# Will this change to a Trainium2 kernel pass its check?

The kernel runs 3 model parts in a row (electra, cnx2, lstm) on the 8 cores of one Trainium2 chip. It is written with Tile and Bass and kept as a source tree under src/, which a build step joins into one file. The check builds it, runs it in the instruction-level simulator with the race detector on, and compares the outputs with a reference. The source before the change passes.

## The change

~~~diff
--- a/src/lstm/chunks.py
+++ b/src/lstm/chunks.py
@@ -12,7 +12,7 @@
         return self.rows == BATCH
     def tile(self, kit, name):
         return kit.tile(f"{name}{self.q}")
-CHUNKS = [Chunk(q, first, steps) for q, (first, steps) in enumerate(((0, 4), (4, 4), (8, 2), (10, 1), (11, 1)))]
-LANDING = (0, 1, 0, 2, 1)
+CHUNKS = [Chunk(q, first, steps) for q, (first, steps) in enumerate(((0, 4), (4, 4), (8, 3), (11, 1)))]
+LANDING = (0, 1, 0, 2)
 PIECES = sorted({c.piece for c in CHUNKS})
 
--- a/src/lstm/leave.py
+++ b/src/lstm/leave.py
@@ -7,9 +7,11 @@
 def total(kit, psum, ex, c):
     nc, parts, y2 = kit.nc, c.parts(kit), c.tile(kit, "y2_")
     ps = psum.tile([P, 512], F32, name="y2_ps", tag="one")
+    out = ps[0 : c.rows, 0:CELLS]
+    nc.tensor.matmul(out, lhsT=kit.tile(f"pick{c.piece}")[:], rhs=kit.norm8[:, 2, :], start=True, stop=False)
     for r in range(8):
-        nc.tensor.matmul(ps[0 : c.rows, 0:CELLS], lhsT=tables.columns_of(kit, c.piece, r), rhs=parts[:, r * CELLS : (r + 1) * CELLS], start=r == 0, stop=r == 7)
-    nc.vector.tensor_tensor(y2[:], ps[0 : c.rows, 0:CELLS], c.tile(kit, "base")[:], ALU.add)
+        nc.tensor.matmul(out, lhsT=tables.columns_of(kit, c.piece, r), rhs=parts[:, r * CELLS : (r + 1) * CELLS], start=False, stop=r == 7)
+    nc.vector.tensor_tensor(y2[:], out, c.tile(kit, "o_in")[:], ALU.add)
     ex.gather((landing(kit, c), y2[:], "R (g i) c -> S (R i) (g c)", dict(i=c.piece)))
 def store(kit, c):
     kit.store(kit.outs[2][c.start : c.start + c.rows, :], landing(kit, c))
--- a/src/lstm/mlp.py
+++ b/src/lstm/mlp.py
@@ -9,18 +9,16 @@
         for k in range(K):
             nc.tensor.matmul(out, lhsT=kit.w_mup[:, k, m * P : (m + 1) * P], rhs=h[:, :, k, :], start=k == 0, stop=k == K - 1)
         nc.scalar.activation(hid[:, m, :], ps[:, 0 : c.rows], ACT.Relu, bias=kit.l_col("b_mup", m), scale=1.0)
-def down(kit, psum, ex, c):
-    (narrow if c.narrow else wide)(kit, psum, ex, c)
-def wide(kit, psum, ex, c):
+def down(kit, psum, ex, c, n):
     nc, hid, part = kit.nc, c.tile(kit, "m_hid"), c.tile(kit, "part_out")
-    for n in range(DIM // WIDTH):
-        ps = psum.tile([P, 512], F32, name="mdown_ps", tag="one")
-        for k in range(KH):
-            nc.tensor.matmul(ps[0 : c.rows, :], lhsT=hid[:, k, :], rhs=kit.w_mdown[:, k, n * WIDTH : (n + 1) * WIDTH], start=k == 0, stop=k == KH - 1)
-        copy = nc.vector.tensor_copy if n % 2 else nc.scalar.copy
-        copy(part[0 : c.rows, n * WIDTH : (n + 1) * WIDTH], ps[0 : c.rows, :])
-    ex.scatter((c.parts(kit), part[0 : c.rows, :], "R (S i) c -> S (R i) c", dict(i=c.piece)))
-def narrow(kit, psum, ex, c):
+    ps = psum.tile([P, 512], F32, name="mdown_ps", tag="one")
+    for k in range(KH):
+        nc.tensor.matmul(ps[0 : c.rows, :], lhsT=hid[:, k, :], rhs=kit.w_mdown[:, k, n * WIDTH : (n + 1) * WIDTH], start=k == 0, stop=k == KH - 1)
+    copy = nc.vector.tensor_copy if n % 2 else nc.scalar.copy
+    copy(part[0 : c.rows, n * WIDTH : (n + 1) * WIDTH], ps[0 : c.rows, :])
+    if n == THIRDS - 1:
+        ex.scatter((c.parts(kit), part[0 : c.rows, :], "R (S i) c -> S (R i) c", dict(i=c.piece)))
+def down_at_once(kit, psum, ex, c):
     nc, hid, part = kit.nc, c.tile(kit, "m_hid"), c.tile(kit, "part_out")
     rows, half = slice(0, THIRDS * BATCH), WIDTH // 2
     for i in range(2):
--- a/src/lstm/norm.py
+++ b/src/lstm/norm.py
@@ -16,7 +16,6 @@
     mid, h = tile("n_mid", CELLS), c.tile(kit, "normed")[:]
     nc.vector.scalar_tensor_tensor(mid, v[:], both[:, 0:1], vectors[:, 0, :], ALU.subtract, ALU.mult)
     nc.vector.scalar_tensor_tensor(h, mid, var, vectors[:, 1, :], ALU.mult, ALU.add)
-    nc.vector.tensor_tensor(c.tile(kit, "base")[:], v[:], vectors[:, 2, :], ALU.add)
 def turned(kit, psum, ex, c):
     nc, n, h, out = kit.nc, c.rows, c.tile(kit, "normed"), c.tile(kit, "hT_out")
     ident = kit.ident[0:n, 0:n]
--- a/src/lstm/pipeline.py
+++ b/src/lstm/pipeline.py
@@ -5,12 +5,12 @@
 GAPS = {
     0: [("fill", 1, 0), ("load", 0)], 1: [("fill", 1, 1), ("load", 1)], 2: [("fill", 2, 0), ("load", 2)], 3: [("fill", 2, 1), ("load", 3)],
     4: [("project", 0), ("load", 4)], 5: [("fill", 3, 0), ("norm", 0), ("load", 5)], 6: [("turn", 0), ("fill", 3, 1), ("load", 6)],
-    7: [("up", 0), ("old", 1, 0)], 8: [("project", 1), ("old", 1, 1)], 9: [("down", 0), ("norm", 1), ("old", 0, 0)],
-    10: [("turn", 1), ("project", 2), ("total", 0), ("old", 0, 1)], 11: [("up", 1), ("project", 3), ("norm", 2)],
+    7: [("up", 0), ("old", 1, 0)], 8: [("project", 1), ("down", 0, 0), ("old", 1, 1)], 9: [("down", 0, 1), ("norm", 1), ("old", 0, 0)],
+    10: [("turn", 1), ("down", 0, 2), ("old", 0, 1)], 11: [("project", 2), ("up", 1)],
 }
 TAIL = [
-    ("turn", 2), ("down", 1), ("norm", 3), ("project", 4), ("store", 0), ("turn", 3), ("up", 2), ("total", 1), ("norm", 4), ("down", 2), ("up", 3),
-    ("down", 3), ("store", 1), ("turn", 4), ("total", 2), ("total", 3), ("store", 2), ("up", 4), ("down", 4), ("total", 4), ("store", 3), ("store", 4),
+    ("norm", 2), ("project", 3), ("down", 1, 0), ("turn", 2), ("down", 1, 1), ("norm", 3), ("down", 1, 2), ("turn", 3), ("up", 2), ("total", 0), ("store", 0),
+    ("down", 2, 0), ("down", 2, 1), ("down", 2, 2), ("up", 3), ("down", 3), ("total", 1), ("store", 1), ("total", 2), ("total", 3), ("store", 2), ("store", 3),
 ]
 class Pipeline:
     def __init__(self, kit, work, psum, ex, stream):
@@ -36,8 +36,8 @@
         norm.turned(self.kit, self.psum, self.ex, CHUNKS[q])
     def up(self, q):
         mlp.up(self.kit, self.psum, CHUNKS[q])
-    def down(self, q):
-        mlp.down(self.kit, self.psum, self.ex, CHUNKS[q])
+    def down(self, q, *third):
+        (mlp.down if third else mlp.down_at_once)(self.kit, self.psum, self.ex, CHUNKS[q], *third)
     def total(self, q):
         leave.total(self.kit, self.psum, self.ex, CHUNKS[q])
     def store(self, q):
--- a/src/lstm/plan.py
+++ b/src/lstm/plan.py
@@ -18,12 +18,12 @@
         Buffer("l_b_o", [1, CELLS], BF, "start", "tail"),
         Buffer("w_mup", [P, K, HID], BF, "enter", "tail"),
         Buffer("w_mdown", [P, KH, DIM], BF, "enter", "tail"),
-        Buffer("norm8", [8, 3, CELLS], BF, "start", "conv1"),
+        Buffer("norm8", [8, 3, CELLS], BF, "start", "tail"),
     ]
     for n in PIECES:
         out += [
-            Buffer(f"pick{n}", [8, 8 * n], BF, "conv1", "conv1"),
-            Buffer(f"vectors{n}", [8 * n, 3, CELLS], BF, "conv1", "tail"),
+            Buffer(f"pick{n}", [8, 8 * n], BF, "conv1", "tail"),
+            Buffer(f"vectors{n}", [8 * n, 2, CELLS], BF, "conv1", "tail"),
             Buffer(f"spread{n}", [8 * n, 15 * n], BF, "conv1", "tail"),
             Buffer(f"mean{n}", [8 * n, 8 * n], F32, "conv1", "tail"),
         ]
@@ -35,7 +35,6 @@
             Buffer(f"o_out{q}", [P, CELLS], F32, "steps", "tail"),
             Buffer(f"normed{q}", [c.rows, CELLS], BF, "steps", "tail"),
             Buffer(f"o_in{q}", [c.rows, CELLS], F32, "start", "tail"),
-            Buffer(f"base{q}", [c.rows, CELLS], F32, "steps", "tail"),
             Buffer(f"y2_{q}", [c.rows, CELLS], BF, "steps", "tail"),
             Buffer(f"hT_out{q}", [P, K, c.piece], BF, "steps", "tail"),
             Buffer(f"hT_in{q}", [P, 8, K, c.piece], BF, "start", "tail"),
--- a/src/lstm/project.py
+++ b/src/lstm/project.py
@@ -1,32 +1,20 @@
-from src.common.kit import ALU, F32, P
+from src.common.kit import F32, P
 from src.lstm.config import BATCH, CELLS, K, THIRDS, state_column
 def run(kit, psum, ex, c):
-    (narrow if c.narrow else wide)(kit, psum, ex, c)
-def state(kit, step, k):
-    col = state_column(k)
-    return kit.trail[:, step, col : col + BATCH]
-def wide(kit, psum, ex, c):
-    out = c.tile(kit, "o_out")[0 : c.rows, :]
+    nc, out, x = kit.nc, c.tile(kit, "o_out"), c.tile(kit, "x_cols")
     ps = psum.tile([P, 512], F32, name="proj_ps", tag="one")
-    rows = [ps[st * BATCH : (st + 1) * BATCH, 0:CELLS] for st in range(c.steps)]
-    for st in range(c.steps):
-        kit.nc.tensor.matmul(rows[st], lhsT=kit.ones_row[:, 0:BATCH], rhs=kit.l_b_o[:], start=True, stop=False)
+    width = CELLS // THIRDS if c.narrow else CELLS
+    tiles = [(c.first, slice(j * width, (j + 1) * width)) for j in range(THIRDS)] if c.narrow else [(c.first + st, slice(0, CELLS)) for st in range(c.steps)]
+    band = lambda i: slice(i * BATCH, (i + 1) * BATCH)
+    for i, (step, cols) in enumerate(tiles):
+        nc.tensor.matmul(ps[band(i), 0:width], lhsT=kit.ones_row[:, 0:BATCH], rhs=kit.l_b_o[:, cols], start=True, stop=False)
+        nc.tensor.matmul(ps[band(i), 0:width], lhsT=kit.ident[band(i), band(i)], rhs=x[band(i), 0:width], start=False, stop=False)
     for k in range(K):
-        for st in range(c.steps):
-            kit.nc.tensor.matmul(rows[st], lhsT=state(kit, c.first + st, k), rhs=kit.l_w_o[:, k, :], start=False, stop=k == K - 1)
-    kit.nc.vector.tensor_tensor(out, ps[0 : c.rows, 0:CELLS], c.tile(kit, "x_cols")[0 : c.rows, :], ALU.add)
-    ex.scatter((c.tile(kit, "o_in")[:], out, "R (S i) c -> S (R i) c", dict(i=c.piece)))
-def narrow(kit, psum, ex, c):
-    n = CELLS // THIRDS
-    part, cols = slice(0, THIRDS * BATCH), [slice(j * n, (j + 1) * n) for j in range(THIRDS)]
-    out, x = c.tile(kit, "o_out")[part, 0:n], c.tile(kit, "x_cols")[part, 0:n]
-    ps = psum.tile([P, 512], F32, name="proj_ps", tag="one")
-    rows = [ps[j * BATCH : (j + 1) * BATCH, 0:n] for j in range(THIRDS)]
-    for j in range(THIRDS):
-        kit.nc.tensor.matmul(rows[j], lhsT=kit.ones_row[:, 0:BATCH], rhs=kit.l_b_o[:, cols[j]], start=True, stop=False)
-    for k in range(K):
-        for j in range(THIRDS):
-            kit.nc.tensor.matmul(rows[j], lhsT=state(kit, c.first, k), rhs=kit.l_w_o[:, k, cols[j]], start=False, stop=k == K - 1)
-    kit.nc.vector.tensor_tensor(out, ps[part, 0:n], x, ALU.add)
-    ex.scatter((c.tile(kit, "o_in")[:], out, "R (n S i) c -> S (R i) (n c)", dict(n=THIRDS, i=c.piece)))
+        for i, (step, cols) in enumerate(tiles):
+            at = state_column(k)
+            nc.tensor.matmul(ps[band(i), 0:width], lhsT=kit.trail[:, step, at : at + BATCH], rhs=kit.l_w_o[:, k, cols], start=False, stop=k == K - 1)
+    all_rows = slice(0, len(tiles) * BATCH)
+    nc.scalar.copy(out[all_rows, 0:width], ps[all_rows, 0:width])
+    form, sizes = ("R (n S i) c -> S (R i) (n c)", dict(n=THIRDS, i=c.piece)) if c.narrow else ("R (S i) c -> S (R i) c", dict(i=c.piece))
+    ex.scatter((c.tile(kit, "o_in")[:], out[all_rows, 0:width], form, sizes))
 
--- a/src/lstm/tables.py
+++ b/src/lstm/tables.py
@@ -16,12 +16,10 @@
     nc.tensor.transpose(ps[0:8, 0:m], core[0:m, :], ident)
     nc.vector.tensor_copy(kit.tile(f"pick{n}")[:], ps[0:8, 0:m])
 def vectors(kit, psum, n):
-    m, wide = 8 * n, 2 * CELLS
-    for lo in (0, wide):
-        cols = min(3 * CELLS, lo + wide) - lo
-        ps = psum.tile([P, 512], F32, name="norm8_ps", tag="one")
-        kit.nc.tensor.matmul(ps[0:m, 0:cols], lhsT=kit.tile(f"pick{n}")[:], rhs=kit.norm8[:].rearrange("r v c -> r (v c)")[:, lo : lo + cols], start=True, stop=True)
-        kit.nc.scalar.copy(kit.tile(f"vectors{n}")[:].rearrange("p v c -> p (v c)")[:, lo : lo + cols], ps[0:m, 0:cols])
+    m, cols = 8 * n, 2 * CELLS
+    ps = psum.tile([P, 512], F32, name="norm8_ps", tag="one")
+    kit.nc.tensor.matmul(ps[0:m, 0:cols], lhsT=kit.tile(f"pick{n}")[:], rhs=kit.norm8[:, 0:2, :].rearrange("r v c -> r (v c)"), start=True, stop=True)
+    kit.nc.scalar.copy(kit.tile(f"vectors{n}")[:].rearrange("p v c -> p (v c)"), ps[0:m, 0:cols])
 def columns_of(kit, n, r):
     return kit.tile(f"spread{n}")[:, 7 * n - n * r : 15 * n - n * r]
 
--- a/src/schedule.py
+++ b/src/schedule.py
@@ -59,6 +59,7 @@
     ffn.up(kit, psum)
     taps.build(kit, 0, range(3, 6))
     ffn.down(kit, work, psum)
+    stream.run(cnx2_load.rest(kit))
     electra_out.send(kit, ex)
 def second_layer(kit, ex, work, psum, stream):
     nc = kit.nc
@@ -82,7 +83,7 @@
         warm.spin(kit, psum, 6)
         up.run(kit, work, psum, b)
         stream.hold(kit.tile(f"hid{b}")[0:1, 0, 0:16])
-        stream.run(lstm_load.drive(kit, 3) + lstm_load.projection(kit) if b else lstm_load.drive(kit, 0, 1))
+        stream.run(lstm_load.drive(kit, 2, 3) if b else lstm_load.drive(kit, 0, 1))
         down.partial(kit, work, psum, ex, b)
         if b == 0:
             taps.build(kit, 1, range(3, 5))
@@ -100,7 +101,7 @@
                 cnx2_out.turned(kit, ex, half)
         if b == 0:
             stream.hold(kit.u1[0:1, 5, 0:16])
-            stream.run(cnx2_load.rest(kit) + lstm_load.drive(kit, 2))
+            stream.run(lstm_load.projection(kit))
     cnx2_out.rows(kit, psum, ex)
 def third_layer(kit, ex, work, psum, stream):
     psum.use(gates_a=[0, 1], gates_b=[2, 3], one=[4, 5, 6])
~~~

## Review

The change regroups LSTM chunks, removes the base tiles, lengthens norm8 and pick lifetimes and moves three weight loads in src/schedule.py. Which phases, streams and PSUM bank assignments does src/schedule.py set around those moved loads?

~~~text
$ cat -n src/schedule.py | sed -n '30,109p'
30	        for c in CHUNKS[:-1]:
31	            ex.landing_in_dram(f"y2_d{c.q}", [c.rows, DIM], BF)
32	        with ex.open(), tc.manual_schedule(engines=ENGINES):
33	            stream = Stream(kit)
34	            first_layer(kit, ex, work, psum, stream)
35	            second_layer(kit, ex, work, psum, stream)
36	            third_layer(kit, ex, work, psum, stream)
37	def first_layer(kit, ex, work, psum, stream):
38	    stream.run(electra_load.first(kit))
39	    consts.build(kit)
40	    psum.use(one=[0, 1, 2, 3, 4, 5, 6])
41	    warm.spin(kit, psum, 8)
42	    columns = [electra_load.vectors(kit), cnx2_load.vectors(kit), lstm_load.vectors(kit)]
43	    stream.run(columns[0].loads("act"))
44	    everyones, own = lstm_load.small(kit)
45	    stream.run(columns[1].loads("pool") + columns[2].loads("pool"))
46	    stream.run(electra_load.own_rows(kit) + electra_load.rest(kit) + cnx2_load.gains(kit) + everyones + lstm_load.back(kit, 0, 1))
47	    qkv.run(kit, psum)
48	    psum.use(two=[0, 2], mix=[4], low=[6], high=[7])
49	    attention.run(kit, work, psum)
50	    psum.use(one=[0, 1, 2, 3, 4, 5, 6])
51	    mix.send(kit, ex)
52	    stream.hold(kit.mix_in[0:1, 0, 0:16])
53	    stream.run(electra_load.last(kit) + cnx2_load.first(kit) + own + lstm_load.back(kit, 2, 3))
54	    for c in columns[1:]:
55	        c.turn(psum)
56	    taps.build(kit, 0, range(3))
57	    warm.spin(kit, psum, 6)
58	    mix.run(kit, work, psum)
59	    ffn.up(kit, psum)
60	    taps.build(kit, 0, range(3, 6))
61	    ffn.down(kit, work, psum)
62	    electra_out.send(kit, ex)
63	def second_layer(kit, ex, work, psum, stream):
64	    nc = kit.nc
65	    psum.use(one=[0, 1, 2], sum=[3, 6], two=[4], small=[6])
66	    enter.run(kit, psum)
67	    conv = Conv(kit, psum, 0)
68	    for half in HALVES:
69	        conv.run(half)
70	    for b in range(BLOCKS):
71	        send(kit, work, psum, ex, b, conv)
72	        if b == 0:
73	            enter.residual(kit, 0, kit.taken0, 0, WINDOW, masked=True)
74	            taps.build(kit, 1, range(2))
75	            taps.build(kit, 1, range(2, 3), nc.scalar)
76	        else:
77	            down.keep_full(kit, 0, totals)
78	            enter.residual(kit, 1, [kit.x1_full[:, a, :] for a in range(KD)], HALO, MAIN)
79	            for n in PIECES:
80	                tables.build(kit, work, psum, n)
81	                tables.vectors(kit, psum, n)
82	        warm.spin(kit, psum, 6)
83	        up.run(kit, work, psum, b)
84	        stream.hold(kit.tile(f"hid{b}")[0:1, 0, 0:16])
85	        stream.run(lstm_load.drive(kit, 3) + lstm_load.projection(kit) if b else lstm_load.drive(kit, 0, 1))
86	        down.partial(kit, work, psum, ex, b)
87	        if b == 0:
88	            taps.build(kit, 1, range(3, 5))
89	            taps.build(kit, 1, range(5, 6), nc.scalar)
90	            conv = Conv(kit, psum, 1)
91	        else:
92	            start.run(kit, psum)
93	            for k in range(KIN):
94	                gates.add_up(kit, k)
95	        warm.spin(kit, psum, 7)
96	        for half, totals in down.reduce(kit, psum, b):
97	            if b == 0:
98	                conv.run(half)
99	            else:
100	                cnx2_out.turned(kit, ex, half)
101	        if b == 0:
102	            stream.hold(kit.u1[0:1, 5, 0:16])
103	            stream.run(cnx2_load.rest(kit) + lstm_load.drive(kit, 2))
104	    cnx2_out.rows(kit, psum, ex)
105	def third_layer(kit, ex, work, psum, stream):
106	    psum.use(gates_a=[0, 1], gates_b=[2, 3], one=[4, 5, 6])
107	    for c in CHUNKS:
108	        stream.run(lstm_load.residual(kit, c))
109	    Pipeline(kit, work, psum, ex, stream).run()
~~~

Lines 38-109 of src/schedule.py show one hand-ordered program: rest moves from line 103 to after ffn.down, and projection moves from line 85 to line 103. Which lifetimes does src/lstm/plan.py give the LSTM weights, norm8, pick and x_cols tiles?

~~~text
$ cat -n src/lstm/plan.py | sed -n '1,70p'
1	from src.common.arena import Buffer
2	from src.common.kit import BF, F32, P
3	from src.lstm.chunks import CHUNKS, LANDING, PIECES
4	from src.lstm.config import BATCH, CELLS, DIM, GATES, HID, K, KH, STEPS, TRAIL, WIDE
5	def buffers():
6	    out = [
7	        Buffer("l_rows", [P, P], BF, "start", "mix"),
8	        Buffer("l_cols", [P, P], F32, "start", "tail"),
9	        Buffer("w_back", [P, K, GATES], BF, "start", "steps"),
10	        Buffer("w_in", [P, K, GATES], BF, "start", "steps"),
11	        Buffer("b_in", [1, GATES], BF, "start", "steps"),
12	        Buffer("h0", [BATCH, DIM], BF, "start", "drive"),
13	        Buffer("c0", [BATCH, CELLS], BF, "start", "drive"),
14	        Buffer("h0T", [P, K, BATCH], BF, "start", "steps"),
15	        Buffer("cell", [P, WIDE], F32, "start", "steps"),
16	        Buffer("zone", [P, STEPS * TRAIL], BF, "start", "tail"),
17	        Buffer("l_w_o", [P, K, CELLS], BF, "enter", "tail"),
18	        Buffer("l_b_o", [1, CELLS], BF, "start", "tail"),
19	        Buffer("w_mup", [P, K, HID], BF, "enter", "tail"),
20	        Buffer("w_mdown", [P, KH, DIM], BF, "enter", "tail"),
21	        Buffer("norm8", [8, 3, CELLS], BF, "start", "conv1"),
22	    ]
23	    for n in PIECES:
24	        out += [
25	            Buffer(f"pick{n}", [8, 8 * n], BF, "conv1", "conv1"),
26	            Buffer(f"vectors{n}", [8 * n, 3, CELLS], BF, "conv1", "tail"),
27	            Buffer(f"spread{n}", [8 * n, 15 * n], BF, "conv1", "tail"),
28	            Buffer(f"mean{n}", [8 * n, 8 * n], F32, "conv1", "tail"),
29	        ]
30	    out += [Buffer(f"part_in{i}", [P, DIM], BF, "start", "tail") for i in set(LANDING)]
31	    for c in CHUNKS:
32	        q = c.q
33	        out += [
34	            Buffer(f"x_cols{q}", [P, CELLS], BF, "drive", "tail"),
35	            Buffer(f"o_out{q}", [P, CELLS], F32, "steps", "tail"),
36	            Buffer(f"normed{q}", [c.rows, CELLS], BF, "steps", "tail"),
37	            Buffer(f"o_in{q}", [c.rows, CELLS], F32, "start", "tail"),
38	            Buffer(f"base{q}", [c.rows, CELLS], F32, "steps", "tail"),
39	            Buffer(f"y2_{q}", [c.rows, CELLS], BF, "steps", "tail"),
40	            Buffer(f"hT_out{q}", [P, K, c.piece], BF, "steps", "tail"),
41	            Buffer(f"hT_in{q}", [P, 8, K, c.piece], BF, "start", "tail"),
42	            Buffer(f"m_hid{q}", [P, KH, c.rows], BF, "steps", "tail"),
43	            Buffer(f"part_out{q}", [P, DIM], BF, "steps", "tail"),
44	        ]
45	    return out
~~~

src/lstm/plan.py lines 9-44 give the named lifetimes, with norm8 and pick ending at conv1 and x_cols living from drive to tail. Which definitions in src/common hold the phases, the streams and the arena?

~~~text
$ grep -rnE 'def |^[A-Z_]+ = |^class ' src/common
src/common/warm.py:2:def spin(kit, psum, count, cols=512):
src/common/kit.py:3:ACT = mybir.ActivationFunctionType
src/common/kit.py:4:ALU = mybir.AluOpType
src/common/kit.py:5:AX = mybir.AxisListType
src/common/kit.py:6:CORES = 8
src/common/kit.py:7:P = 128
src/common/kit.py:8:STORE = 1024
src/common/kit.py:9:class Kit:
src/common/kit.py:10:    def __init__(self, tc, ins, outs):
src/common/kit.py:16:    def __getattr__(self, name):
src/common/kit.py:21:    def pid(self):
src/common/kit.py:25:    def store(self, out, src):
src/common/kit.py:27:    def tile(self, name):
src/common/kit.py:29:def rows(start, count):
src/common/arena.py:2:STAGES = (
src/common/arena.py:5:ALIGN = 32
src/common/arena.py:6:CAPACITY = 176 * 1024
src/common/arena.py:7:class Buffer:
src/common/arena.py:8:    def __init__(self, name, shape, dtype, born, dies):
src/common/arena.py:15:def place(buffers):
src/common/arena.py:26:def assign(buffers):
src/common/arena.py:35:class Arena:
src/common/arena.py:36:    def __init__(self, pool, plans):
src/common/arena.py:41:    def __getitem__(self, name):
src/common/stream.py:1:RING = 24
src/common/stream.py:2:class Stream:
src/common/stream.py:3:    def __init__(self, kit):
src/common/stream.py:6:    def load(self, queue, tile, parts):
src/common/stream.py:17:    def hold(self, sign):
src/common/stream.py:19:    def run(self, loads):
src/common/psum.py:2:BANK = 2048
src/common/psum.py:3:IDLE = 7
src/common/psum.py:4:class Banks:
src/common/psum.py:5:    def __init__(self, pool):
src/common/psum.py:7:    def use(self, **rings):
src/common/psum.py:10:    def tile(self, shape, dtype, name, tag):
src/common/consts.py:4:def buffers():
src/common/consts.py:15:def build(kit):
src/common/columns.py:2:class Columns:
src/common/columns.py:3:    def __init__(self, kit, name):
(61 lines in all)
~~~

src/lstm/plan.py lines 17-44 name phases but no byte offsets. Which tiles and queues do drive, projection and residual use in src/lstm/load.py?

~~~text
$ cat -n src/lstm/load.py | sed -n '1,80p'
1	from src.common.columns import Columns
2	from src.common.kit import P, rows
3	from src.lstm.config import CELLS, DIM, GROUP, GROUPS, K, THIRDS
4	def vectors(kit):
5	    cols = Columns(kit, "l")
6	    cols.add("b_mup", kit.ins["lstm_b_mup"])
7	    return cols
8	def mine(kit, gate):
9	    return rows(kit.pid * CELLS + gate * DIM, CELLS)
10	def small(kit):
11	    ins = kit.ins
12	    b_in = [(kit.b_in[:, g * CELLS : (g + 1) * CELLS], ins["lstm_b_in"][mine(kit, g)].unsqueeze(0)) for g in range(4)]
13	    norm = [(kit.norm8[:, i, :], ins[f"lstm_{name}"].rearrange("(r c) -> r c", r=8)) for i, name in enumerate(("g_m", "b_m", "b_mdown"))]
14	    whole = [(kit.h0, ins["lstm_h0"]), (kit.c0, ins["lstm_c0"]), (kit.l_b_o, ins["lstm_b_o"].unsqueeze(0))]
15	    return [("sp", tile, [(tile[:], src)]) for tile, src in whole] + [("sp", kit.norm8, norm)], [("sp", kit.b_in, b_in)]
16	def by_state(dst, w):
17	    low, high = slice(0, GROUP), slice(GROUP, P)
18	    one = w.rearrange("(r p t) n -> t p r n", r=8, t=GROUPS)
19	    two = w.rearrange("(j h p t) n -> h t p j n", j=4, h=2, t=GROUPS)
20	    return [(dst[low, 0:8, :], one[0]), (dst[high, 0:8, :], one[1]), (dst[low, 8:K, :], two[0, 2]), (dst[high, 8:K, :], two[1, 2])]
21	def gate_matrix(kit, name, gates, arrange):
22	    w, dst = kit.ins[f"lstm_{name}"], kit.tile(name)
23	    return [("sp", dst, arrange(dst[:, :, g * CELLS : (g + 1) * CELLS], w[:, mine(kit, g)])) for g in gates]
24	def drive(kit, *gates):
25	    return gate_matrix(kit, "w_in", gates, lambda dst, w: [(dst, w.rearrange("(k p) n -> p k n", p=P))])
26	def back(kit, *gates):
27	    return gate_matrix(kit, "w_back", gates, by_state)
28	def projection(kit):
29	    return [("sp", kit.l_w_o, by_state(kit.l_w_o[:], kit.ins["lstm_w_o"]))]
30	def feed_forward(kit):
31	    one = kit.ins["lstm_w_mup"].rearrange("(r c) n -> c r n", c=CELLS)
32	    two = one[P:CELLS, :, :].rearrange("p (j h) n -> h p j n", h=2)
33	    up = [(kit.w_mup[:, 4 * i : 4 * i + 4, :], one[0:P, 4 * i : 4 * i + 4, :]) for i in range(2)]
34	    up += [(kit.w_mup[i * GROUP : (i + 1) * GROUP, 8:K, :], two[i]) for i in range(2)]
35	    down = [(kit.w_mdown[:, k, :], kit.ins["lstm_w_mdown"][k * P : (k + 1) * P, :]) for k in range(3)]
36	    return [("sp", kit.w_mup, [part]) for part in up] + [("sp", kit.w_mdown, [part]) for part in down]
37	def residual(kit, c):
38	    src, dst = kit.y1_d[c.start : c.start + c.rows, :].rearrange("p (r c) -> p r c", c=CELLS)[:, rows(kit.pid % 4, 1), :], c.tile(kit, "x_cols")
39	    if not c.narrow:
40	        return [("sp", dst, [(dst[0 : c.rows, :], src)])]
41	    n = CELLS // THIRDS
42	    return [("sp", dst, [(dst[j * c.rows : (j + 1) * c.rows, 0:n], src[:, :, j * n : (j + 1) * n]) for j in range(THIRDS)])]
~~~

src/lstm/load.py shows queue sp for drive, projection, feed_forward and residual. One hazard is chunk 2 landing in the same part_in0 tile as chunk 0 on another core. Where are scatter, gather and landings defined?

~~~text
$ grep -rnE 'def (scatter|gather|landing|open|send|exchange|rest|parts|store)|landing_in_dram|LANDING|^class |semaphore|STAGES' src
src/electra/mix.py:4:def send(kit, ex):
src/electra/attention.py:6:class Attention:
src/electra/load.py:27:def rest(kit):
src/electra/out.py:2:def send(kit, ex):
src/cnx2/down.py:9:def landing(kit, b):
src/cnx2/grn.py:11:def send(kit, psum, ex, b, size):
src/cnx2/conv.py:5:class Conv:
src/cnx2/conv.py:15:def send(kit, work, psum, ex, b, conv):
src/cnx2/load.py:24:def rest(kit):
src/schedule.py:15:from src.lstm.chunks import CHUNKS, LANDING, PIECES
src/schedule.py:27:        ex.landing(*[f"part_in{i}" for i in set(LANDING)], *[f"{name}{c.q}" for c in CHUNKS for name in ("o_in", "hT_in")])
src/schedule.py:28:        ex.landing_in_dram("y0_d", [640, 512], BF)
src/schedule.py:29:        ex.landing_in_dram("y1_d", [384, 768], BF)
src/schedule.py:31:            ex.landing_in_dram(f"y2_d{c.q}", [c.rows, DIM], BF)
src/common/kit.py:9:class Kit:
src/common/kit.py:25:    def store(self, out, src):
src/common/arena.py:2:STAGES = (
src/common/arena.py:7:class Buffer:
src/common/arena.py:10:        self.born, self.dies = STAGES.index(born), STAGES.index(dies)
src/common/arena.py:29:    keys = [lambda b, key=key: (life(b) < len(STAGES) - 1, key(b)) for key in orders]
src/common/arena.py:32:    need = max(sum(b.size for b in buffers if b.born <= s <= b.dies) for s in range(len(STAGES)))
src/common/arena.py:35:class Arena:
src/common/stream.py:2:class Stream:
src/common/stream.py:5:        self.ring = [kit.tc.alloc_semaphore(f"stream{i}") for i in range(RING)]
src/common/psum.py:4:class Banks:
src/common/columns.py:2:class Columns:
src/common/exchange.py:4:class Exchange:
src/common/exchange.py:7:    def landing(self, *names):
src/common/exchange.py:9:    def landing_in_dram(self, name, shape, dtype):
src/common/exchange.py:13:    def open(self):
src/common/exchange.py:22:    def gather(self, *parts):
src/common/exchange.py:24:    def scatter(self, *parts):
src/lstm/gates.py:6:def open_fill(psum):
src/lstm/plan.py:3:from src.lstm.chunks import CHUNKS, LANDING, PIECES
src/lstm/plan.py:30:    out += [Buffer(f"part_in{i}", [P, DIM], BF, "start", "tail") for i in set(LANDING)]
src/lstm/leave.py:5:def landing(kit, c):
src/lstm/leave.py:14:def store(kit, c):
src/lstm/chunks.py:2:class Chunk:
src/lstm/chunks.py:8:    def parts(self, kit):
src/lstm/chunks.py:9:        return kit.tile(f"part_in{LANDING[self.q]}")[0 : self.rows, :]
(44 lines in all)
~~~

src/lstm/chunks.py line 9 maps parts to part_in by LANDING, and src/common/exchange.py holds gather at line 22 and scatter at line 24. What orders a scatter from another core after the earlier read of the same landing tile?

~~~text
$ cat -n src/common/exchange.py | sed -n '1,45p'
1	from contextlib import contextmanager
2	from src.common.kit import CORES
3	GROUP = [list(range(CORES))]
4	class Exchange:
5	    def __init__(self, kit, sems):
6	        self.kit, self.count, self.landings, self.cc = kit, sems, [], None
7	    def landing(self, *names):
8	        self.landings += [self.kit.sb[name] for name in names]
9	    def landing_in_dram(self, name, shape, dtype):
10	        self.kit.t[name] = self.kit.nc.dram_tensor(name, shape, dtype)[:, :]
11	        self.landings.append(self.kit.t[name])
12	    @contextmanager
13	    def open(self):
14	        with self.kit.tc.collective(replica_groups=GROUP, shared_outs=[x[:] for x in self.landings], sems=self.count) as cc:
15	            self.cc, self.free = cc, list(cc.sems)
16	            yield
17	    def _send(self, parts, form):
18	        sem, total = self.free.pop(0), 0
19	        for out, src, pattern, *sizes in parts:
20	            total += self.cc.remote_dma_broadcast_einops(out, src, remote_sem=sem, sizes=sizes[0] if sizes else None, **{form: pattern})
21	        self.cc.wait_inc(sem, total, acquire=[part[0] for part in parts])
22	    def gather(self, *parts):
23	        self._send(parts, "repeat")
24	    def scatter(self, *parts):
25	        self._send(parts, "rearrange")
~~~

src/common/exchange.py lines 17-21 give each send its own semaphore and one acquire on its landing, and no acknowledgement for reuse. So part_in0 reuse needs another chain. On which engine does kit.store sit, as src/common/kit.py shows?

~~~text
$ cat -n src/common/kit.py | sed -n '1,32p'
1	from concourse import bass, mybir
2	BF, F32 = mybir.dt.bfloat16, mybir.dt.float32
3	ACT = mybir.ActivationFunctionType
4	ALU = mybir.AluOpType
5	AX = mybir.AxisListType
6	CORES = 8
7	P = 128
8	STORE = 1024
9	class Kit:
10	    def __init__(self, tc, ins, outs):
11	        whole = lambda x: x[(slice(None),) * len(x.shape)]
12	        self.tc, self.nc = tc, tc.nc
13	        self.ins, self.outs = {k: whole(v) for k, v in ins.items()}, [whole(x) for x in outs]
14	        self.t, self.sb = {}, None
15	        self._pid = None
16	    def __getattr__(self, name):
17	        if name.startswith("__"):
18	            raise AttributeError(name)
19	        return self.t[name] if name in self.t else self.sb[name]
20	    @property
21	    def pid(self):
22	        if self._pid is None:
23	            self._pid = self.nc.sync.partition_id()
24	        return self._pid
25	    def store(self, out, src):
26	        self.nc.sync.dma_start(out=out, in_=src, max_dma_last_dim=STORE)
27	    def tile(self, name):
28	        return self.t[name] if name in self.t else self.sb[name]
29	def rows(start, count):
30	    return bass.ds(start, count)
~~~

src/common/kit.py line 26 puts kit.store on nc.sync. The other half of the part_in0 hazard is the engine that issues remote_dma_broadcast_einops. Which library lines set that engine and wait_inc?

~~~text
$ grep -rnE 'def (remote_dma_broadcast_einops|wait_inc|collective|remote_dma_broadcast|shared_out)|acquire=|acquire:|trigger_engine|remote_sem|shared_outs' lib/concourse
(library or docs, not printed)
~~~

The grep pointed to bass.py line 811, in class BassGpSimd, for the remote send, and to quad_alltoall.py line 747 for wait_inc. Which engine carries the wait, and does it order later sends from the same core?

~~~text
$ cat -n lib/concourse/kernels/custom_comms/quad_alltoall.py | sed -n '690,769p'
(library or docs, not printed)
~~~

Those lines describe a special stream whose wait sits on the Pool queue; they did not show the ordinary tc.collective wait, nor whether it orders later sends. Which documentation lines say where that wait is carried?

~~~text
$ grep -rnE 'wait_inc|acquire|landing|WAR|peer.*(read|overwrit|write)|shared_outs' docs
(library or docs, not printed)
~~~

The grep pointed to 02-tile.md lines 87, 120 and 328-329; it did not settle how an ordinary wait is carried. Second hazard: rest now loads before enter, perhaps before its tile is born. Which tiles does rest fill, and what are their stages?

~~~text
$ grep -rnE '^STAGES|^    "start|def rest|"w_(up|down|mup|mdown)|kit\.w_(up|down)|Buffer\(.*"(enter|conv0|conv1|mid0|mid1|taps|ffn|mix|residual|drive|steps)", "|Buffer\(.*, "(enter|conv0|ffn)"\)' src
src/electra/plan.py:10:        Buffer("e_cols", [P, P], F32, "start", "ffn"),
src/electra/plan.py:14:        Buffer("e_b_down", [1, DIM], BF, "start", "ffn"),
src/electra/plan.py:17:        Buffer("e_g_m", [SPREAD, DIM], BF, "start", "ffn"),
src/electra/plan.py:18:        Buffer("e_b_m", [SPREAD, DIM], BF, "start", "ffn"),
src/electra/plan.py:19:        Buffer("e_w_up", [P, KD, HID], BF, "start", "ffn"),
src/electra/plan.py:20:        Buffer("e_w_down", [P, KH, DIM], BF, "start", "ffn"),
src/electra/plan.py:28:        Buffer("x1", [OWN, DIM], BF, "mix", "ffn"),
src/electra/plan.py:29:        Buffer("x1T", [P, KD, OWN], BF, "ffn", "ffn"),
src/electra/plan.py:30:        Buffer("e_hid", [P, KH, OWN], BF, "ffn", "ffn"),
src/electra/plan.py:31:        Buffer("y0", [OWN, DIM], BF, "ffn", "tail"),
src/electra/load.py:27:def rest(kit):
src/cnx2/plan.py:8:        Buffer("edge", [P, WINDOW], F32, "start", "conv0"),
src/cnx2/plan.py:9:        Buffer("u0", [P, 4, WINDOW], BF, "enter", "conv0"),
src/cnx2/load.py:20:    out = [whole(kit, "edge", kit.nc.inline_tensor(edge, name="edge_table")[rows(kit.pid, 1), :].to_broadcast([P, WINDOW])), weight(kit, "w_up", 0), weight(kit, "w_down", 0)]
src/cnx2/load.py:24:def rest(kit):
src/cnx2/load.py:25:    return [weight(kit, "w_up", 1), weight(kit, "w_down", 1)]
src/common/arena.py:2:STAGES = (
src/common/arena.py:3:    "start", "qkv", "attend", "mix", "ffn", "enter", "conv0", "up0", "down0", "conv1", "up1", "down1", "leave", "drive", "steps", "tail",
src/lstm/plan.py:17:        Buffer("l_w_o", [P, K, CELLS], BF, "enter", "tail"),
src/lstm/plan.py:19:        Buffer("w_mup", [P, K, HID], BF, "enter", "tail"),
src/lstm/plan.py:20:        Buffer("w_mdown", [P, KH, DIM], BF, "enter", "tail"),
src/lstm/plan.py:25:            Buffer(f"pick{n}", [8, 8 * n], BF, "conv1", "conv1"),
src/lstm/plan.py:26:            Buffer(f"vectors{n}", [8 * n, 3, CELLS], BF, "conv1", "tail"),
src/lstm/plan.py:27:            Buffer(f"spread{n}", [8 * n, 15 * n], BF, "conv1", "tail"),
src/lstm/plan.py:28:            Buffer(f"mean{n}", [8 * n, 8 * n], F32, "conv1", "tail"),
src/lstm/plan.py:34:            Buffer(f"x_cols{q}", [P, CELLS], BF, "drive", "tail"),
src/lstm/plan.py:35:            Buffer(f"o_out{q}", [P, CELLS], F32, "steps", "tail"),
src/lstm/plan.py:36:            Buffer(f"normed{q}", [c.rows, CELLS], BF, "steps", "tail"),
src/lstm/plan.py:38:            Buffer(f"base{q}", [c.rows, CELLS], F32, "steps", "tail"),
src/lstm/plan.py:39:            Buffer(f"y2_{q}", [c.rows, CELLS], BF, "steps", "tail"),
src/lstm/plan.py:40:            Buffer(f"hT_out{q}", [P, K, c.piece], BF, "steps", "tail"),
src/lstm/plan.py:42:            Buffer(f"m_hid{q}", [P, KH, c.rows], BF, "steps", "tail"),
src/lstm/plan.py:43:            Buffer(f"part_out{q}", [P, DIM], BF, "steps", "tail"),
~~~

src/cnx2/load.py line 25 shows rest fills block 1's w_up and w_down, but no birth of those tiles was printed. The ordinary wait also remains unread. Which births in src/cnx2/plan.py decide whether loading rest after ffn.down precedes its place in the arena?

~~~text
$ cat -n src/cnx2/plan.py | sed -n '1,60p'
1	from src.common.arena import Buffer
2	from src.common.kit import BF, F32, P
3	from src.cnx2.config import BLOCKS, DIM, HID, KD, KH, MAIN, ROWS, TAPS, WIDTHS, WINDOW
4	def buffers():
5	    out = [
6	        Buffer("c_rows", [P, P], BF, "start", "mix"),
7	        Buffer("c_cols", [P, P], F32, "start", "leave"),
8	        Buffer("edge", [P, WINDOW], F32, "start", "conv0"),
9	        Buffer("u0", [P, 4, WINDOW], BF, "enter", "conv0"),
10	        Buffer("x1_full", [P, KD, WINDOW], F32, "down0", "conv1"),
11	        Buffer("y1", [MAIN, DIM], BF, "leave", "tail"),
12	        Buffer("y1T_in", [P, 8, KD, MAIN], BF, "start", "tail"),
13	        Buffer("plain", [P, KD, ROWS], F32, "up0", "down1"),
14	    ]
15	    for b in range(BLOCKS):
16	        w = WIDTHS[b]
17	        last = "leave" if b else "down1"
18	        out += [
19	            Buffer(f"c_g_a{b}", [MAIN, DIM], BF, "start", f"conv{b}"),
20	            Buffer(f"c_b_a{b}", [MAIN, DIM], BF, "start", f"conv{b}"),
21	            Buffer(f"c_w_up{b}", [P, KD, HID], BF, "enter" if b else "start", f"up{b}"),
22	            Buffer(f"c_w_down{b}", [P, KH, DIM], BF, "enter" if b else "start", f"down{b}"),
23	            Buffer(f"diag{b}", [P, KD, TAPS, P], BF, "conv0" if b else "start", f"conv{b}"),
24	            Buffer(f"bl{b}", [P, KD], F32, "enter", f"down{b}"),
25	            Buffer(f"xb{b}", [P, KD, w], F32, "enter" if b == 0 else "conv1", f"down{b}"),
26	            Buffer(f"h_out{b}", [P, KD, MAIN], BF, f"conv{b}", f"up{b}"),
27	            Buffer(f"hid{b}", [P, KH, ROWS], BF, f"up{b}", f"down{b}"),
28	            Buffer(f"scaled{b}", [P, KH, ROWS], BF, f"up{b}", f"down{b}"),
29	            Buffer(f"squares{b}", [P, KH], F32, f"up{b}", f"up{b}"),
30	            Buffer(f"size_out{b}", [1, 1], F32, f"up{b}", f"down{b}"),
31	            Buffer(f"size_in{b}", [1, 8, 1], F32, "start", "tail"),
32	            Buffer(f"y_out{b}", [P, 8, KD, w], BF, f"down{b}", last),
33	            Buffer(f"u{b + 1}", [P, KD, w], BF, f"down{b}", last),
34	        ]
35	    return out
~~~

src/cnx2/plan.py lines 21-22 give both block-1 weights birth at enter, right after ffn in src/common/arena.py; rest now follows ffn.down. The arena offsets and what electra_out.send reads were not read, so this stays open but small. The part_in0 hazard weighs most. Does the check report cores overwriting chunk 0's partial sums before another core's total 0?

## Verdict

1. The change merges chunks 2 and 3, reorders GAPS and TAIL, moves loads and adds the bias and residual through matmuls.
2. Chunks 0 and 2 still share part_in0 (LANDING; src/lstm/chunks.py line 9). src/common/exchange.py lines 17-21 give each send its own semaphore and no acknowledgement that a peer has read its landing.
3. Before, total 0 stood in gap 10, ahead of turn 2. A peer's turned hT of chunk 2 therefore likely followed its reading of part_in0 on the tensor engine; up 2 needed that arrival, and down 2 scattered after it.
4. Now turn 2 and turn 3 precede total 0. Between total 0 and the scatter in down 2, a peer sends y2 of chunk 0; in the listed order its reader is store 0, on nc.sync (src/common/kit.py line 26). The remote send is among the GpSimd bindings. A fast core can likely overwrite part_in0 while a slow core still has to read it.
5. Open: the engine of the ordinary wait_inc was not read. If Pool waits in trace order, the y2 wait would close this; likely it goes to the reader.
6. rest fills tiles born at enter, after ffn.down (src/cnx2/plan.py lines 21-22); overlaps likely get local waits. Offsets, the matmul bands at partition 96, and capacity remain open, with less weight.

Forecast: data race.

## The check

~~~text
tile_stack_electra_cnx2_lstm.py: 45 modules, 1204 lines
E   concourse.bass_interp.WorkerRaceCondition: Worker process crashed during simulation: 1 (exit code 1), 2 (exit code 1), 3 (exit code 1), 4 (exit code 1), 5 (exit code 1), 6 (exit code 1), 7 (exit code 1), 8 (exit code 1)
E   Worker 1 raised bass_rust.PsumBankConflict: PSUM bank conflict (core 0): PE WRITE(proj_ps_2112) and the earlier PE WRITE(proj_ps_2112) both use PSUM bank 4, partitions 32-63, and nothing orders them: the earlier instruction is PE instruction #2060 and engine PE is only synchronized with PE instructions through #1868. PSUM collision: two Tensor Engine matmuls from different row tiles (stationary operands at SBUF partitions 0 and 32, tiling mode 32x32) write the same PSUM bank quadrant (partitions 32-63 and 32-63) without ordering. The PE array runs different row tiles of one tiling mode concurrently; on trn2 this is NRT error 1004 (PSUM_COLLISION) at 4 or more fp32 columns per matmul and silently wrong sums at 1-2 columns. Order the two with a semaphore wait, or put them on different banks. (neuron-cc's scheduler fences such pairs, in a pass concourse does not run; Tile serializes the accesses to each PSUM bank.)
E   Prior Instruction I-2115 :  PE Matmult out=[dt.float32@proj_ps_2112_set+16384:[[512, 32], [1, 192]]] in=[dt.bfloat16@l_b_o_211_set:[[192, 1], [1, 192]], dt.bfloat16@ones_row_171_set:[[512, 1], [1, 32]]] start_tensor_calc=True stop_tensor_calc=False tile_size=(32, 32) tile_position=(0, 32) ldweights=False  layer=timed_kernel
E   Current Instruction I-2116 :  PE Matmult out=[dt.float32@proj_ps_2112_set+16384:[[512, 32], [1, 192]]] in=[dt.bfloat16@x_cols0_1484_set+6144:[[192, 32], [1, 192]], dt.bfloat16@ident_164_set+4128:[[128, 32], [1, 32]]] start_tensor_calc=False stop_tensor_calc=False tile_size=(32, 32) tile_position=(32, 32) ldweights=False  layer=timed_kernel
E   Prior WRITE AP: PhysicalAccessPattern(ap=[[512, 32], [1, 192]], offset=16384, dtype=dt.float32, dynamic_ap_info=None, memref='proj_ps_2112', memsetref='proj_ps_2112_set', shape_register=None, bass_ap=None)
E   Current WRITE AP: PhysicalAccessPattern(ap=[[512, 32], [1, 192]], offset=16384, dtype=dt.float32, dynamic_ap_info=None, memref='proj_ps_2112', memsetref='proj_ps_2112_set', shape_register=None, bass_ap=None)
E   Prior Instruction Traceback:
E     File "test_sim_stack_electra_cnx2_lstm.py", line 1161, in test_tile_stack_electra_cnx2_lstm
E       _rtest()
E     File "test_sim_stack_electra_cnx2_lstm.py", line 867, in test_tile_stack_electra_cnx2_lstm
E       _ret = tile_stack_electra_cnx2_lstm_kernel(tc, ins, outs)
E     File "src/main.py:6, in tile_stack_electra_cnx2_lstm_kernel
E       schedule__run(tc, ins, outs)
E     File "src/schedule.py:36, in schedule__run
E       schedule__third_layer(kit, ex, work, psum, stream)
E     File "src/schedule.py:110, in schedule__third_layer
E       lstm_pipeline__Pipeline(kit, work, psum, ex, stream).run()
E     File "src/lstm/pipeline.py:52, in run
E       self.emit(lstm_pipeline__GAPS[i])
E     File "src/lstm/pipeline.py:56, in emit
E       getattr(self, name)(*args)
E     File "src/lstm/pipeline.py:32, in project
E       lstm_project__run(self.kit, self.psum, self.ex, lstm_chunks__CHUNKS[q])
E     File "src/lstm/project.py:10, in lstm_project__run
E       nc.tensor.matmul(ps[band(i), 0:width], lhsT=kit.ones_row[:, 0:lstm_config__BATCH], rhs=kit.l_b_o[:, cols], start=True, stop=False)
E   Current Instruction Traceback:
E     File "test_sim_stack_electra_cnx2_lstm.py", line 1161, in test_tile_stack_electra_cnx2_lstm
E       _rtest()
E     File "test_sim_stack_electra_cnx2_lstm.py", line 867, in test_tile_stack_electra_cnx2_lstm
E       _ret = tile_stack_electra_cnx2_lstm_kernel(tc, ins, outs)
E     File "src/main.py:6, in tile_stack_electra_cnx2_lstm_kernel
E       schedule__run(tc, ins, outs)
E     File "src/schedule.py:36, in schedule__run
E       schedule__third_layer(kit, ex, work, psum, stream)
E     File "src/schedule.py:110, in schedule__third_layer
E       lstm_pipeline__Pipeline(kit, work, psum, ex, stream).run()
E     File "src/lstm/pipeline.py:52, in run
E       self.emit(lstm_pipeline__GAPS[i])
E     File "src/lstm/pipeline.py:56, in emit
E       getattr(self, name)(*args)
...
E       lstm_project__run(self.kit, self.psum, self.ex, lstm_chunks__CHUNKS[q])
E     File "src/lstm/project.py:11, in lstm_project__run
E       nc.tensor.matmul(ps[band(i), 0:width], lhsT=kit.ident[band(i), band(i)], rhs=x[band(i), 0:width], start=False, stop=False)
E   (The other workers' errors are in this exception's `raised`, and on stderr.)
1 failed
~~~

## Finding the cause

The run stopped on a PSUM bank conflict at src/lstm/project.py line 11, on partitions 32-63, where the verdict's open item had named the matmul bands at partition 96; part_in0 was not reported. The cure likely needs one row tile. Where is kit.ident defined and how do other matmuls slice it?

~~~text
$ grep -rnE 'ident|ones_row|x_cols' src
src/electra/mix.py:9:    nc.tensor.matmul(ps[0:OWN, :], lhsT=kit.ones_row[:, 0:OWN], rhs=kit.e_b_o[:], start=True, stop=False)
src/electra/ffn.py:16:    nc.tensor.matmul(ps[0:OWN, :], lhsT=kit.ones_row[:, 0:OWN], rhs=kit.e_b_down[:], start=True, stop=False)
src/electra/qkv.py:25:        nc.tensor.matmul(out, lhsT=kit.ones_row[:, 0:P], rhs=kit.b_v[:], start=False, stop=True)
src/cnx2/down.py:44:            nc.tensor.matmul(total, lhsT=kit.ident[:], rhs=parts[:, r, half, :], start=r == 0, stop=r == 7)
src/cnx2/taps.py:9:                engine.activation(out, kit.ident[:], ACT.Copy, scale=tap)
src/cnx2/taps.py:11:                kit.nc.vector.tensor_scalar(out, kit.ident[:], tap, None, ALU.mult)
src/cnx2/out.py:9:        nc.tensor.transpose(ps[0:MAIN, a * P : (a + 1) * P], kit.u2[:, a, :], kit.ident[:])
src/common/consts.py:1:from concourse.masks import make_identity
src/common/consts.py:6:        Buffer("ident", [P, P], BF, "start", "tail"),
src/common/consts.py:7:        Buffer("ones_row", [1, 512], BF, "start", "tail"),
src/common/consts.py:17:    make_identity(nc, kit.ident[:])
src/common/consts.py:18:    for name, value in (("zeros", 0.0), ("ones_row", 1.0), ("ones_f", 1.0), ("minus_half", -0.5), ("half", 0.5)):
src/common/columns.py:26:        self.kit.nc.tensor.transpose(ps[:, 0:P], self.rows[:], self.kit.ident[:])
src/common/turns.py:6:        kit.nc.tensor.transpose(ps[0:width, i * n : (i + 1) * n], src[:, i * width : (i + 1) * width], kit.ident[0:n, 0:n])
src/lstm/gates.py:17:        nc.tensor.matmul(out, lhsT=gate_columns(kit.b_in[:], g, t), rhs=kit.ones_row[:, 0 : FILL * BATCH], start=False, stop=False, skip_group_check=True)
src/lstm/norm.py:21:    ident = kit.ident[0:n, 0:n]
src/lstm/norm.py:23:    nc.tensor.transpose(ps[:, 0:n], h[:, 0:P], ident)
src/lstm/norm.py:25:        nc.tensor.transpose(ps[half * GROUP : (half + 1) * GROUP, P : P + n], h[:, P:CELLS], ident)
src/lstm/start.py:12:            nc.tensor.transpose(ps[half * GROUP : (half + 1) * GROUP, cols], group(kit.h0[:, core * CELLS : (core + 1) * CELLS], t), kit.ident[0:BATCH, 0:BATCH])
src/lstm/start.py:16:        nc.tensor.transpose(ps[GROUP:P, i * BATCH : (i + 1) * BATCH], group(kit.c0[:], t), kit.ident[0:BATCH, 0:BATCH])
src/lstm/tables.py:5:    ident = kit.ident[0:m, 0:m]
src/lstm/tables.py:7:    nc.vector.tensor_reduce(same[0:m, 0:n], ident.rearrange("p (r i) -> p i r", i=n), axis=AX.X, op=ALU.add)
src/lstm/tables.py:13:    nc.vector.tensor_reduce(summed[0:m, :], ident.rearrange("p (r i) -> p r i", i=n), axis=AX.X, op=ALU.add)
src/lstm/tables.py:16:    nc.tensor.transpose(ps[0:8, 0:m], core[0:m, :], ident)
src/lstm/project.py:4:    nc, out, x = kit.nc, c.tile(kit, "o_out"), c.tile(kit, "x_cols")
src/lstm/project.py:10:        nc.tensor.matmul(ps[band(i), 0:width], lhsT=kit.ones_row[:, 0:BATCH], rhs=kit.l_b_o[:, cols], start=True, stop=False)
src/lstm/project.py:11:        nc.tensor.matmul(ps[band(i), 0:width], lhsT=kit.ident[band(i), band(i)], rhs=x[band(i), 0:width], start=False, stop=False)
src/lstm/plan.py:34:            Buffer(f"x_cols{q}", [P, CELLS], BF, "drive", "tail"),
src/lstm/load.py:38:    src, dst = kit.y1_d[c.start : c.start + c.rows, :].rearrange("p (r c) -> p r c", c=CELLS)[:, rows(kit.pid % 4, 1), :], c.tile(kit, "x_cols")
~~~

src/common/consts.py lines 6 and 17 define ident as a full 128-by-128 bfloat16 identity, and src/lstm/norm.py line 21 takes leading squares only. How do the docs order matmuls whose row tiles differ in size but share partition 0?

~~~text
$ grep -rnE 'row tile|tiling mode|PSUM_COLLISION|tile_size.*(96|64)' docs
(library or docs, not printed)
~~~

01-tensor-engine-tiling.md lines 65 and 151-152 showed that different row tiles must not write one bank together and that changing the tiling mode drains the engine. They did not show the simulator's exact rule. Does a contraction that starts at partition 0 remove the conflict?

The message names PE instructions I-2115 and I-2116, lines 10 and 11 of src/lstm/project.py, both writing partitions 32-63 of proj_ps in bank 4. Line 10 multiplies ones_row from partition 0, tile position (0, 32). Line 11, new in the change, multiplies ident[band(i), band(i)] by x[band(i)], which for i=1 starts at partition 32, tile position (32, 32). Both use 32-by-32 tiling, so two row tiles may run together in one bank quadrant, and nothing orders them. The vector engine's addition of x_cols before the change needed no second row tile. A contraction over x_cols rows from partition 0, with the same columns of the identity, selects the same rows, and its operands start at partition 0.

~~~diff
--- a/src/lstm/project.py
+++ b/src/lstm/project.py
@@ -8,7 +8,7 @@
     band = lambda i: slice(i * BATCH, (i + 1) * BATCH)
     for i, (step, cols) in enumerate(tiles):
         nc.tensor.matmul(ps[band(i), 0:width], lhsT=kit.ones_row[:, 0:BATCH], rhs=kit.l_b_o[:, cols], start=True, stop=False)
-        nc.tensor.matmul(ps[band(i), 0:width], lhsT=kit.ident[band(i), band(i)], rhs=x[band(i), 0:width], start=False, stop=False)
+        nc.tensor.matmul(ps[band(i), 0:width], lhsT=kit.ident[0 : len(tiles) * BATCH, band(i)], rhs=x[0 : len(tiles) * BATCH, 0:width], start=False, stop=False)
     for k in range(K):
         for i, (step, cols) in enumerate(tiles):
             at = state_column(k)
~~~

The bank conflict at line 11 will likely be gone. The check may then stop on chunk 2's scatter into part_in0 against another core's total 0, because the wait that could order the two was not read; otherwise it likely passes.

~~~text
tile_stack_electra_cnx2_lstm.py: 45 modules, 1204 lines
E   concourse.bass_interp.WorkerRaceCondition: Worker process crashed during simulation: 1 (exit code 1), 2 (exit code 1), 3 (exit code 1), 4 (exit code 1), 5 (exit code 1), 6 (exit code 1), 7 (exit code 1), 8 (exit code 1)
E   Worker 1 raised bass_rust.RaceCondition: Multi-core race on part_in0_107: prior op issued by core 0, current op issued by core 7 (detected on core 0)
E   WRITE(part_in0_107) without proper synchronization with prior op READ(part_in0_107) which is core 0 PE instruction #3822, but this WRITE is only synchronized with core 0 PE instructions through #3727.
E   Prior Instruction I-3286 :  PE Matmult wait:S[DMAHOSTGEN3_88]>=176 out=[dt.float32@y2_ps_3284_set:[[512, 128], [1, 192]]] in=[dt.bfloat16@part_in0_107_set:[[1536, 128], [1, 192]], dt.bfloat16@spread16_1248_set+112:[[240, 128], [1, 128]]] start_tensor_calc=False stop_tensor_calc=False tile_size=(128, 128) tile_position=(0, 0) ldweights=False  layer=timed_kernel
E   Current Instruction I-3314 :  PL RemoteDMABroadcastHostgenTriggerAnt wait:S[Activation_88]>=140 out=[dt.bfloat16@part_in0_107_set:[[1536, 96], [1, 1536]]] in=[dt.bfloat16@part_out2_3298_set:[[1536, 96], [1, 1536]]] contiguous_bytes=3072 remote_sem=139 remote_sem_name=collective_38_88 local_sem_update=SyncUpdate(sync_type='semaphore', id=173, ant_name='DMAHOSTGEN0_88', update_mode='sem-add-imm', update_value=16, update_reg=None) src_stride_d=3145728 src_stride_i=262144 src_stride_j=0 dst_stride_s=3145728 dst_stride_i=262144 dst_stride_j=0 dim_i=12 dim_j=1 dst_shared=False cce=0 cce_dtype=0 replica_group_size=8 port_peer_only=False  layer=timed_kernel
E   Prior READ AP: PhysicalAccessPattern(ap=[[1536, 128], [1, 192]], offset=0, dtype=dt.bfloat16, dynamic_ap_info=None, memref='part_in0_107', memsetref='part_in0_107_set', shape_register=None, bass_ap=None)
E   Current WRITE AP: PhysicalAccessPattern(ap=[[1536, 12], [1, 1536]], offset=129024, dtype=dt.bfloat16, dynamic_ap_info=None, memref='part_in0_107', memsetref='part_in0_107_set', shape_register=None, bass_ap=None)
E   Shadow view of prior READ:2217
E   Shadow view of current WRITE:2322
E   Prior Instruction Traceback:
E     File "test_sim_stack_electra_cnx2_lstm.py", line 1161, in test_tile_stack_electra_cnx2_lstm
E       _rtest()
E     File "test_sim_stack_electra_cnx2_lstm.py", line 867, in test_tile_stack_electra_cnx2_lstm
E       _ret = tile_stack_electra_cnx2_lstm_kernel(tc, ins, outs)
E     File "src/main.py:6, in tile_stack_electra_cnx2_lstm_kernel
E       schedule__run(tc, ins, outs)
E     File "src/schedule.py:36, in schedule__run
E       schedule__third_layer(kit, ex, work, psum, stream)
E     File "src/schedule.py:110, in schedule__third_layer
E       lstm_pipeline__Pipeline(kit, work, psum, ex, stream).run()
E     File "src/lstm/pipeline.py:53, in run
E       self.emit(lstm_pipeline__TAIL)
E     File "src/lstm/pipeline.py:56, in emit
E       getattr(self, name)(*args)
E     File "src/lstm/pipeline.py:42, in total
E       lstm_leave__total(self.kit, self.psum, self.ex, lstm_chunks__CHUNKS[q])
E     File "src/lstm/leave.py:13, in lstm_leave__total
E       nc.tensor.matmul(out, lhsT=lstm_tables__columns_of(kit, c.piece, r), rhs=parts[:, r * lstm_config__CELLS : (r + 1) * lstm_config__CELLS], start=False, stop=r == 7)
E   Current Instruction Traceback:
E     File "test_sim_stack_electra_cnx2_lstm.py", line 1161, in test_tile_stack_electra_cnx2_lstm
E       _rtest()
E     File "test_sim_stack_electra_cnx2_lstm.py", line 867, in test_tile_stack_electra_cnx2_lstm
E       _ret = tile_stack_electra_cnx2_lstm_kernel(tc, ins, outs)
E     File "src/main.py:6, in tile_stack_electra_cnx2_lstm_kernel
E       schedule__run(tc, ins, outs)
E     File "src/schedule.py:36, in schedule__run
E       schedule__third_layer(kit, ex, work, psum, stream)
E     File "src/schedule.py:110, in schedule__third_layer
E       lstm_pipeline__Pipeline(kit, work, psum, ex, stream).run()
E     File "src/lstm/pipeline.py:53, in run
...
E       trigger = self.tc.nc.gpsimd.remote_dma_broadcast_einops(
E     File "concourse/bass.py", line 830, in remote_dma_broadcast_einops
E   (The other workers' errors are in this exception's `raised`, and on stderr.)
1 failed
~~~

The identity change removed the bank conflict, and the run now stops on the part_in0 race that the review named: total 0 on core 0 against core 7's chunk 2 scatter. A cure must respect other landing uses. What else names part_in, y2_d, hT_in or landing in src/?

~~~text
$ grep -rnE 'part_in|y2_d|hT_in|landing\(|y1T_in|parts\(kit\)|LANDING' src
src/cnx2/down.py:9:def landing(kit, b):
src/cnx2/down.py:35:        ex.scatter((landing(kit, b)[:, :, half, :], out[:, :, half, :], "R p S a t -> S p R a t"))
src/cnx2/down.py:38:    parts, xb, low, totals = landing(kit, b), kit.tile(f"xb{b}"), kit.tile(f"u{b + 1}"), []
src/cnx2/plan.py:12:        Buffer("y1T_in", [P, 8, KD, MAIN], BF, "start", "tail"),
src/cnx2/out.py:4:    ex.gather((kit.y1T_in[:, :, half, :], kit.u2[:, half, :], "R p a t -> S p R a t"))
src/schedule.py:15:from src.lstm.chunks import CHUNKS, LANDING, PIECES
src/schedule.py:26:        ex.landing("zone", "size_in0", "size_in1", "y1T_in")
src/schedule.py:27:        ex.landing(*[f"part_in{i}" for i in set(LANDING)], *[f"{name}{c.q}" for c in CHUNKS for name in ("o_in", "hT_in")])
src/schedule.py:31:            ex.landing_in_dram(f"y2_d{c.q}", [c.rows, DIM], BF)
src/common/exchange.py:7:    def landing(self, *names):
src/lstm/gates.py:9:    nc, x = kit.nc, kit.y1T_in
src/lstm/norm.py:30:    ex.gather((c.tile(kit, "hT_in")[:], out[:], "R p k i -> S p R k i"))
src/lstm/mlp.py:5:    nc, h, hid = kit.nc, c.tile(kit, "hT_in"), c.tile(kit, "m_hid")
src/lstm/mlp.py:20:        ex.scatter((c.parts(kit), part[0 : c.rows, :], "R (S i) c -> S (R i) c", dict(i=c.piece)))
src/lstm/mlp.py:32:    ex.scatter((c.parts(kit), part[rows, 0:WIDTH], "R (n S i) c -> S (R i) (n c)", dict(n=THIRDS, i=c.piece)))
src/lstm/plan.py:3:from src.lstm.chunks import CHUNKS, LANDING, PIECES
src/lstm/plan.py:30:    out += [Buffer(f"part_in{i}", [P, DIM], BF, "start", "tail") for i in set(LANDING)]
src/lstm/plan.py:40:            Buffer(f"hT_in{q}", [P, 8, K, c.piece], BF, "start", "tail"),
src/lstm/leave.py:5:def landing(kit, c):
src/lstm/leave.py:6:    return kit.y1T_in[0 : c.rows].rearrange("p r a t -> p (r a t)")[:, 0:DIM] if c is CHUNKS[-1] else c.tile(kit, "y2_d")
src/lstm/leave.py:8:    nc, parts, y2 = kit.nc, c.parts(kit), c.tile(kit, "y2_")
src/lstm/leave.py:15:    ex.gather((landing(kit, c), y2[:], "R (g i) c -> S (R i) (g c)", dict(i=c.piece)))
src/lstm/leave.py:17:    kit.store(kit.outs[2][c.start : c.start + c.rows, :], landing(kit, c))
src/lstm/chunks.py:9:        return kit.tile(f"part_in{LANDING[self.q]}")[0 : self.rows, :]
src/lstm/chunks.py:16:LANDING = (0, 1, 0, 2)
~~~

Which order do GAPS and TAIL now hold in src/lstm/pipeline.py, and how does the emission walk them?

~~~text
$ cat -n src/lstm/pipeline.py | sed -n '1,58p'
1	from src.common import warm
2	from src.lstm import gates, leave, load, mlp, norm, project, step
3	from src.lstm.chunks import CHUNKS
4	from src.lstm.config import FILL, STEPS
5	GAPS = {
6	    0: [("fill", 1, 0), ("load", 0)], 1: [("fill", 1, 1), ("load", 1)], 2: [("fill", 2, 0), ("load", 2)], 3: [("fill", 2, 1), ("load", 3)],
7	    4: [("project", 0), ("load", 4)], 5: [("fill", 3, 0), ("norm", 0), ("load", 5)], 6: [("turn", 0), ("fill", 3, 1), ("load", 6)],
8	    7: [("up", 0), ("old", 1, 0)], 8: [("project", 1), ("down", 0, 0), ("old", 1, 1)], 9: [("down", 0, 1), ("norm", 1), ("old", 0, 0)],
9	    10: [("turn", 1), ("down", 0, 2), ("old", 0, 1)], 11: [("project", 2), ("up", 1)],
10	}
11	TAIL = [
12	    ("norm", 2), ("project", 3), ("down", 1, 0), ("turn", 2), ("down", 1, 1), ("norm", 3), ("down", 1, 2), ("turn", 3), ("up", 2), ("total", 0), ("store", 0),
13	    ("down", 2, 0), ("down", 2, 1), ("down", 2, 2), ("up", 3), ("down", 3), ("total", 1), ("store", 1), ("total", 2), ("total", 3), ("store", 2), ("store", 3),
14	]
15	class Pipeline:
16	    def __init__(self, kit, work, psum, ex, stream):
17	        self.kit, self.work, self.psum, self.ex, self.stream = kit, work, psum, ex, stream
18	        self.gates, self.done = {}, 0
19	    def fill(self, q, g):
20	        if q not in self.gates:
21	            self.gates[q] = gates.open_fill(self.psum)
22	        gates.fill(self.kit, self.gates[q], q, g)
23	    def old(self, i, half):
24	        out, src = self.kit.outs[i], (self.kit.y0_d, self.kit.y1_d)[i]
25	        rows = out.shape[0] // 2
26	        self.stream.hold(self.kit.trail[0:1, self.done - 1, 32:48])
27	        self.kit.store(out[half * rows : (half + 1) * rows, :], src[half * rows : (half + 1) * rows, :])
28	    def load(self, i):
29	        self.stream.hold(self.kit.trail[0:1, self.done - 1, 32:48])
30	        self.stream.run([load.feed_forward(self.kit)[i]])
31	    def project(self, q):
32	        project.run(self.kit, self.psum, self.ex, CHUNKS[q])
33	    def norm(self, q):
34	        norm.run(self.kit, self.work, self.psum, CHUNKS[q])
35	    def turn(self, q):
36	        norm.turned(self.kit, self.psum, self.ex, CHUNKS[q])
37	    def up(self, q):
38	        mlp.up(self.kit, self.psum, CHUNKS[q])
39	    def down(self, q, *third):
40	        (mlp.down if third else mlp.down_at_once)(self.kit, self.psum, self.ex, CHUNKS[q], *third)
41	    def total(self, q):
42	        leave.total(self.kit, self.psum, self.ex, CHUNKS[q])
43	    def store(self, q):
44	        leave.store(self.kit, CHUNKS[q])
45	    def run(self):
46	        warm.spin(self.kit, self.psum, 10)
47	        for g in range(2):
48	            self.fill(0, g)
49	        for i in range(STEPS):
50	            step.run(self.kit, self.work, self.ex, self.gates[i // FILL], i)
51	            self.done = i + 1
52	            self.emit(GAPS[i])
53	        self.emit(TAIL)
54	    def emit(self, items):
55	        for name, *args in items:
56	            getattr(self, name)(*args)
~~~

Those lines show TAIL walked in list order, with total 0 after turn 3. Chunk 2 overwrites chunk 0. Does giving chunk 2 its own landing, letting chunk 3 reuse part_in0 and placing total 0 before turn 3 restore a chain?

The message names core 0's PE read I-3286, in total 0 (src/lstm/leave.py line 13), and core 7's remote write I-3314 into part_in0. By LANDING (src/lstm/chunks.py line 16) chunks 0 and 2 share it. The change's TAIL (src/lstm/pipeline.py line 12) puts turn 2 and turn 3 before total 0, so a peer's hT of chunk 2, on which up 2 and down 2 depend, no longer shows that the peer read part_in0. The store 0 entry does not hold the GpSimd trigger back. With chunk 2 alone in part_in2 and chunk 3 in part_in0, total 0 ahead of turn 3 gives the order total 0, turn 3, the hT arrival, up 3, down 3 and its scatter.

~~~diff
--- a/src/lstm/chunks.py
+++ b/src/lstm/chunks.py
@@ -13,6 +13,6 @@
     def tile(self, kit, name):
         return kit.tile(f"{name}{self.q}")
 CHUNKS = [Chunk(q, first, steps) for q, (first, steps) in enumerate(((0, 4), (4, 4), (8, 3), (11, 1)))]
-LANDING = (0, 1, 0, 2)
+LANDING = (0, 1, 2, 0)
 PIECES = sorted({c.piece for c in CHUNKS})
 
--- a/src/lstm/pipeline.py
+++ b/src/lstm/pipeline.py
@@ -9,7 +9,7 @@
     10: [("turn", 1), ("down", 0, 2), ("old", 0, 1)], 11: [("project", 2), ("up", 1)],
 }
 TAIL = [
-    ("norm", 2), ("project", 3), ("down", 1, 0), ("turn", 2), ("down", 1, 1), ("norm", 3), ("down", 1, 2), ("turn", 3), ("up", 2), ("total", 0), ("store", 0),
+    ("norm", 2), ("project", 3), ("down", 1, 0), ("turn", 2), ("down", 1, 1), ("norm", 3), ("down", 1, 2), ("total", 0), ("turn", 3), ("up", 2), ("store", 0),
     ("down", 2, 0), ("down", 2, 1), ("down", 2, 2), ("up", 3), ("down", 3), ("total", 1), ("store", 1), ("total", 2), ("total", 3), ("store", 2), ("store", 3),
 ]
 class Pipeline:
~~~

The race on part_in0 will likely be gone, since each core's total 0 precedes its turn 3, which every core's up 3 needs before the scatter of down 3. The number of part_in tiles stays three, so memory likely fits, and the check likely passes.

~~~text
tile_stack_electra_cnx2_lstm.py: 45 modules, 1204 lines
Relative error of output 0 in the simulator: 3.222e-03
Relative error of output 1 in the simulator: 4.461e-03
Relative error of output 2 in the simulator: 5.401e-03
1 passed
~~~

The fix was run again with one part left out at a time (lines of the changed kernel):
- src/lstm/chunks.py:16: needed; without it: E   concourse.bass_interp.WorkerRaceCondition: Worker process crashed during simulation: 1 (exit code 1), 2 (exit code 1), 3 (exit code 1), 4 (exit code 1), 5 (exit code 1), 6 (exit code 1), 7 (exit c
- src/lstm/pipeline.py:12: needed; without it: E   concourse.bass_interp.WorkerRaceCondition: Worker process crashed during simulation: 1 (exit code 1), 2 (exit code 1), 3 (exit code 1), 5 (exit code 1), 6 (exit code 1), 7 (exit code 1), 8 (exit c
- src/lstm/project.py:11: needed; without it: E   concourse.bass_interp.WorkerRaceCondition: Worker process crashed during simulation: 1 (exit code 1), 2 (exit code 1), 3 (exit code 1), 4 (exit code 1), 5 (exit code 1), 6 (exit code 1), 7 (exit c

## Why

In src/lstm/project.py, for i=1, line 10's operands started at partition 0 and new line 11's at partition 32; these row tiles wrote partitions 32-63 of proj_ps unordered, and the first run raised PsumBankConflict. With line 11 contracting from partition 0, the next run raised RaceCondition: core 7's chunk 2 scatter into part_in0 was unordered with core 0's read in total 0. Reusing part_in0 for chunk 3 and placing total 0 before turn 3 passed; omitting any of the three edits failed.

Item 6 slipped in giving the matmul bands less weight: row tiles at partitions 0 and 32 stopped the first run.

In both passing versions, matmuls into proj_ps contracted from partition 0 and each total reading a part_in tile that a later chunk reused preceded that chunk's turn; the first two runs broke one or both.

Read before the verdict: src/schedule.py:30-109, src/lstm/plan.py:1-70, src/lstm/load.py:1-80, src/common/exchange.py:1-45, src/common/kit.py:1-32, lib/concourse/kernels/custom_comms/quad_alltoall.py:690-769, src/cnx2/plan.py:1-60.
